# Will this change to a Trainium2 kernel pass its check?

The kernel runs 3 model parts in a row (loftr, citri, dsdec) on the 8 cores of one Trainium2 chip. It is written with Tile and Bass and kept as a source tree under src/, which a build step joins into one file. The check builds it, runs it in the instruction-level simulator with the race detector on, and compares the outputs with a reference. The source before the change passes.

## The change

~~~diff
--- a/src/citri/plan.py
+++ b/src/citri/plan.py
@@ -7,6 +7,6 @@
     "ident gb2 h3p hidp psend wup wdown wgate wupg wuk wukT lat0 lat1 lat2 latT "
 )
 DOWN = (
-    "ident y0o vc2 hid2 precv wdown yT ysum ysb wsq lat3 lat4 lat5 latT "
+    "ones5 ident y0o vc2 hid2 precv wdown yT ysum ysb wsq lat3 lat4 lat5 latT "
 )
 
--- a/src/common/arena.py
+++ b/src/common/arena.py
@@ -35,7 +35,7 @@
     ("qn", [128, 2, 48], BF), ("qr", [64, 2, 48], BF), ("qs", [128, 8, 10, 6], BF), ("qall", [128, 8, 10, 6], BF), ("qpad", [128, 5, 6, 32], BF),
     ("kvs", [48, 72], BF), ("kvall", [6, 8, 72], BF), ("latn", [6, 576], BF), ("lsq", [6, 4], F32), ("krt", [64, 6], BF),
     ("P", [96, 2, 513], BF), ("smx", [96, 2, 8], F32), ("PT", [128, 2, 4, 96], BF), ("pn", [96, 2, 6], BF), ("PTn", [6, 2, 96], BF), ("ctxT", [128, 4, 96], BF),
-    ("y2T", [128, 16, 48], BF), ("y2r", [48, 2048], BF), ("rotT", [64, 6, 513], BF),
+    ("y2T", [128, 16, 48], BF), *((f"y2r{q}", [48, 512], BF) for q in range(4)), ("rotT", [64, 6, 513], BF),
 ]
 PSEND = [("psend", [128, 8, 128], BF)]
 ACT3B = [
@@ -90,6 +90,7 @@
         for name, (offset, shape, dtype) in spots.items():
             setattr(self, name, nc.alloc_sbuf_tensor_at(name, shape, dtype, offset=offset))
         self.lat, self.wuv = [getattr(self, f"lat{b}") for b in range(6)], [getattr(self, f"wuv{b}") for b in range(4)]
+        self.y2r = [getattr(self, f"y2r{q}") for q in range(4)]
         self.bank = [nc.alloc_psum_tensor(f"bank{i}", [128, 512], F32) for i in range(BANKS)]
     def pick(self, names, banks):
         return [getattr(self, n)[:] for n in names.split()] + [self.bank[int(b)][:] for b in banks]
--- a/src/common/kernel.py
+++ b/src/common/kernel.py
@@ -7,7 +7,7 @@
 RING = 8
 SMALL = "gains taps citri dsdec edge x0 x1 loftr keys values issued latent"
 SECTIONS = "state dense pair down gate attend project mlp final"
-MARKS = "state gate kvs qs mixs os hid3 pair y0 rows0 y0r h3 parts rows1 y1"
+MARKS = "state gate kvs qs mixs os hid3 pair y0 rows0 y0r h3 parts rows1 y1 out0 out1 out2 out3"
 ROWS = "y0 y1 fs"
 class Kernel:
     def __init__(self, tc, ins, outs):
--- a/src/dsdec/final.py
+++ b/src/dsdec/final.py
@@ -14,14 +14,14 @@
     nc.vector.wait_ge(k.dve, n.dve)
     nc.vector.tensor_tensor(a.y2T[:, 0:2, :], a.fs[:].rearrange("p (i t) -> p i t", i=2), a.xn[:, 0:2, :], OP.add).then_inc(k.dve, 1)
     nc.vector.wait_ge(k.far.fs, arrivals(1))
-    for h, at in ((0, 2), (1, 8)):
-        end = 8 * h + 8
+    for q in range(4):
+        at, end = max(4 * q, 2), 4 * q + 4
         nc.vector.tensor_tensor(a.y2T[:, at:end, :], o[:, at:end, :], a.xn[:, at:end, :], OP.add).then_inc(k.dve, 1)
-    for h in range(2):
-        nc.tensor.wait_ge(k.dve, n.dve + h + 2)
-        transposes.turn(k, h, ((a.y2T[:, 8 * h + b, :], b * 128) for b in range(8))).then_inc(k.pe, 1)
-    for h, (engine, copy, sem) in enumerate(((nc.scalar, nc.scalar.copy, k.act), (nc.vector, nc.vector.tensor_copy, k.dve))):
-        engine.wait_ge(k.pe, n.pe + h + 1)
-        copy(a.y2r[:, h * 1024:h * 1024 + 1024], a.bf(h)[0:48, :]).then_inc(sem, 1)
-    return n._replace(pe=n.pe + 2, act=n.act + 1, dve=n.dve + 4)
+    for q in range(4):
+        nc.tensor.wait_ge(k.dve, n.dve + q + 2)
+        transposes.turn(k, q, ((a.y2T[:, 4 * q + b, :], b * 128) for b in range(4))).then_inc(k.pe, 1)
+        engine, copy = ((nc.scalar, nc.scalar.copy), (nc.vector, nc.vector.tensor_copy))[q % 2]
+        engine.wait_ge(k.pe, n.pe + q + 1)
+        copy(a.y2r[q][:], a.bf(q)[0:48, 0:512]).then_inc(getattr(k.mark, f"out{q}"), 1)
+    return n._replace(pe=n.pe + 4, dve=n.dve + 5)
 
--- a/src/dsdec/plan.py
+++ b/src/dsdec/plan.py
@@ -3,16 +3,16 @@
     "ident ones5 eps e2r sq sqb vc2 gl wex yT y0o y1T y1r x3f x3 x3q xg vc3 r3 r3c ones10 wq3 wkv qn qr turn wukT rot rotT wgate "
 )
 ATTEND = (
-    "ident eps qall qpad kvall latn lsq gc krt turn latT rotT P smx PT whose pn PTn lat0 lat1 lat2 lat3 lat4 lat5 ctxT wuv0 wuv1 wuv2 "
+    "ones5 ident eps qall qpad kvall latn lsq gc krt turn latT rotT P smx PT whose pn PTn lat0 lat1 lat2 lat3 lat4 lat5 ctxT wuv0 wuv1 wuv2 "
     "wuv3 wo3 wupg fall "
 )
 PROJECT = (
-    "wo3 mixall "
+    "ones5 wo3 mixall "
 )
 MLP = (
-    "oall x3 xn xnq vc3 xg2 ones11 eps r4 wgate wupg wdown3 gt ut tt "
+    "ones5 oall x3 xn xnq vc3 xg2 ones11 eps r4 wgate wupg wdown3 gt ut tt "
 )
 FINAL = (
-    "hidall wdown3 fall fs xn y2T y2r ident "
+    "ones5 hidall wdown3 fall fs xn y2T ident "
 )
 
--- a/src/schedule.py
+++ b/src/schedule.py
@@ -96,6 +96,7 @@
         n = down.own(k, n)
         n = gate.squeeze(k, n, k.mark.gate)
         n = cache.latents(k, n, 3, ((3, 4, 0), (5, 6, 0), (1, 2, 0)))
+        consts.warm(k, 7, 16)
         close(k, n, "down")
     return n
 def third(k, n):
@@ -105,7 +106,7 @@
         stream.run(k, plan3.WGATE, load3.third(k))
         n = gate.excite(k, n)
         n = o = out2.own(k, n)
-        consts.warm(k, 0, 16)
+        consts.warm(k, 0, 22)
         n = gate.forward(k, n)
         n = query3.norm(k, n)
         n = q = query3.project(k, n, k.mark.kvs)
@@ -145,6 +146,7 @@
             n = weights.turn(k, n, t, scaled[t])
         n = context.context(k, n)
         n = context.mix(k, n, k.mark.mixs)
+        consts.warm(k, 3, 24)
         close(k, n, "attend")
     return n
 def run(k):
@@ -164,8 +166,9 @@
     k.tc.no_sync_barrier()
     n = fourth(k, n)
     oproj3.gather_mix(k)
-    with section(k, "project", "4", plan3.PROJECT, ("os", 1, k.a.os[:])):
+    with section(k, "project", "34", plan3.PROJECT, ("os", 1, k.a.os[:])):
         n = oproj3.oproj(k, n, k.mark.os)
+        consts.warm(k, 3, 32)
         close(k, n, "project")
     oproj3.gather_o(k)
     stream.release(k)
@@ -174,17 +177,20 @@
         stream.run(k, plan3.WDOWN, load3.sixth(k))
         n = mlp3.norm(k, n)
         n = mlp3.gate(k, n, k.mark.hid3)
+        consts.warm(k, 5, 24)
         close(k, n, "mlp")
     with solo(k, "y1", k.y1[:, :], k.a.y1r[:]):
         rows.keep(k, out2.places(k, k.y1), k.own.y1)
         rows.landed(k, k.y1, k.far.y1, 2, (k.own.y1, 32), k.mark.y1)
     sent = mlp3.gather_hidden(k)
     rows.store(k, k.y1, k.outs[1], sent)
-    with section(k, "final", "014", plan3.FINAL):
+    with section(k, "final", "01234", plan3.FINAL, *((f"out{q}", 1, k.a.y2r[q][:]) for q in range(4))):
         n = d = down3.down(k, n)
         final.send(k, d)
         k.nc.gpsimd.wait_ge(k.sent.pair, 48)
+        consts.warm(k, 1, 30)
         n = final.total(k, n)
         close(k, n, "final")
-    k.nc.scalar.dma_start(out=k.outs[2][:, :], in_=k.a.y2r[:])
+    for q in range(4):
+        (k.nc.sync if q % 2 else k.nc.scalar).dma_start(out=k.outs[2][:, q * 512:q * 512 + 512], in_=k.a.y2r[q][:])
 
~~~

## Review

The change splits y2r into four tiles, adds warm-up work on several banks and new marks out0 to out3. This look opens src/schedule.py to see how sections, close and solo are ordered.

~~~text
$ cat -n src/schedule.py | sed -n '1,80p'
1	from src.citri import conv, down, gate, pair, up
2	from src.citri import load as load2
3	from src.citri import norm as norm2
4	from src.citri import out as out2
5	from src.citri import plan as plan2
6	from src.common import consts, rows, stream
7	from src.common.kernel import START
8	from src.common.sections import close, section, solo
9	from src.dsdec import cache, context, final, latent, scores, vectors, weights
10	from src.dsdec import down as down3
11	from src.dsdec import load as load3
12	from src.dsdec import mlp as mlp3
13	from src.dsdec import oproj as oproj3
14	from src.dsdec import plan as plan3
15	from src.dsdec import query as query3
16	from src.loftr import kv, load, mlp, norm, oproj, out, query, state
17	from src.loftr import plan as plan1
18	def first(k):
19	    with section(k, "state", "01234567", plan1.STATE, ("state", 4, k.a.ssend[:])):
20	        load.start(k)
21	        n = consts.fixed(k, START)
22	        k.nc.tensor.wait_ge(k.dve, 1)
23	        consts.warm(k, 3, 60)
24	        n = h = norm.first(k, n)
25	        n = p = kv.project(k, n, 0, h)
26	        n = h = norm.second(k, n)
27	        n = kv.counts(k, n)
28	        n = kv.activate(k, n, 0, p.pe)
29	        n = p = kv.project(k, n, 1, h)
30	        n = kv.activate(k, n, 1, p.pe)
31	        n = kv.state(k, n, k.mark.state)
32	        n = query.project(k, n)
33	        n = load2.taps(k, n)
34	        n = load2.columns(k, n)
35	        n = load.columns(k, n)
36	        n = consts.means(k, n)
37	        n = state.blank(k, n)
38	        consts.warm(k, 3, 24)
39	        close(k, n, "state")
40	    return n
41	def second(k, n):
42	    a = k.a
43	    with section(k, "dense", "01234567", plan1.DENSE + plan2.DENSE,
44	                 ("h3", 1, a.h3[:]), ("y0r", 1, a.y0r[:])):
45	        stream.behind(k, 1)
46	        n = vectors.columns(k, n)
47	        n = mlp.bias(k, n)
48	        n = norm2.bias(k, n)
49	        n = conv.diagonals(k, n, range(8))
50	        n = state.total(k, n)
51	        n = query.mix(k, n)
52	        n = o = oproj.run(k, n)
53	        n = mlp.norm(k, n)
54	        n = mlp.up(k, n)
55	        n = vectors.turn(k, n)
56	        n = mlp.down(k, n)
57	        stream.run(k, plan1.WMUP, load.weights(k, "w_mup", "w_mdown"))
58	        stream.run(k, plan2.WUP, load2.second(k, o.pe))
59	        n = conv.edges(k, n)
60	        load3.latent(k)
61	        n = c = conv.run(k, n)
62	        n = r = out.turn(k, n)
63	        n = vectors.blank(k, n)
64	        n = norm2.run(k, n, c.pe)
65	        k.nc.vector.wait_ge(k.dve, n.dve)
66	        k.nc.vector.nop().then_inc(k.mark.h3, 1)
67	        n = up.run(k, n, True)
68	        n = out.copy(k, n, r.pe)
69	        k.nc.vector.wait_ge(k.dve, n.dve)
70	        k.nc.vector.nop().then_inc(k.mark.y0r, 1)
71	        stream.run(k, plan3.WQ, load3.second(k))
72	        close(k, n, "dense")
73	    k.tc.no_sync_barrier()
74	    return n
75	def half(k, n):
76	    a = k.a
77	    pair.norm(k)
78	    with solo(k, "rows0", k.y0[:, :], a.y0r[:]):
79	        rows.send(k, out.places(k, k.y0), k.far.y0, k.sent.y0)
80	        k.nc.gpsimd.nop().then_inc(k.mark.rows0, 1)
~~~

These lines show the first two sections and that marks such as h3 and y0r are incremented after a vector wait; they did not show where marks are waited for. This look opens src/common/sections.py, named by the imports of src/schedule.py line 8. How do section, close and solo wait on marks, counts and tiles?

~~~text
$ cat -n src/common/sections.py | sed -n '1,80p'
1	CLOSERS = 4
2	def section(k, name, banks, names, *ready):
3	    done = {(getattr(k.fin, name), CLOSERS): k.a.pick(names, banks)} | {(getattr(k.mark, m), value): [tensor] for m, value, tensor in ready}
4	    return k.tc.tile_critical(name=name, done=done)
5	def solo(k, mark, *tensors):
6	    return k.tc.tile_critical(name=mark, done={(getattr(k.mark, mark), 1): list(tensors)})
7	def close(k, n, name):
8	    for engine, sem, count in ((k.nc.tensor, k.pe, n.pe), (k.nc.scalar, k.act, n.act), (k.nc.vector, k.dve, n.dve), (k.nc.gpsimd, k.pool, n.pool)):
9	        engine.wait_ge(sem, count)
10	        engine.nop().then_inc(getattr(k.fin, name), 1)
~~~

sections.py lines 2 to 10 showed that a section's done map ties fin to its named tensors and banks and each mark to one tensor, and that close waits four engine counts first. The open hazard is the warm banks against their live users. This look reads src/common/consts.py. Does warm wait or count ahead of its matmul's write of the bank?

~~~text
$ cat -n src/common/consts.py | sed -n '1,40p'
1	import concourse.bass as bass
2	import numpy as np
3	from src.common.ops import AF, OP
4	from src.loftr.config import ROWS
5	from src.common import transposes
6	def fixed(k, n):
7	    nc, a = k.nc, k.a
8	    for t, v in ((a.ones5[:], 1 / 512), (a.brow[:], 0.0), (a.e0[:], 0.0)):
9	        nc.vector.memset(t, v).then_inc(k.dve, 1)
10	    nc.vector.wait_ge(k.dve, n.dve + 3)
11	    for t, v in ((a.e0[0:1, :], 1.0), (a.eps[:, 0:1], 1e-5), (a.eps[:, 1:2], 1e-6)):
12	        nc.vector.memset(t, v).then_inc(k.dve, 1)
13	    nc.gpsimd.memset(a.ident[:], 0.0).then_inc(k.pool, 1)
14	    nc.gpsimd.wait_ge(k.pool, n.pool + 1)
15	    nc.gpsimd.affine_select(out=a.ident[:], in_=a.ident[:], compare_op=OP.not_equal, fill=1.0, base=0, pattern=[[-1, 128]], channel_multiplier=1).then_inc(k.pool, 1)
16	    return n._replace(dve=n.dve + 6, pool=n.pool + 2)
17	def means(k, n):
18	    for t, v in ((k.a.ones10[:], 1 / 1024), (k.a.ones11[:], 1 / 2048)):
19	        k.nc.vector.memset(t, v).then_inc(k.dve, 1)
20	    return n._replace(dve=n.dve + 2)
21	def warm(k, bank, count):
22	    for i in range(count):
23	        k.nc.tensor.matmul(k.a.f32(bank)[:, 0:128], k.a.ones5[:], k.a.ones5[:], start=True, stop=True)
24	def edges(k, engine, pid):
25	    table = np.ones((8, 128, 4), np.float32)
26	    own = np.zeros(256, np.float32)
27	    for first, count, before, after in ROWS:
28	        own[first + before:first + count - after] = 1
29	    table[:, :, 0], table[:, :, 1] = own[:128], own[128:]
30	    table[0, :, 2] = 0
31	    table[7, :, 3] = 0
32	    masks = k.nc.inline_tensor(table, name="masks")
33	    engine.dma_start(out=k.a.edge[:], in_=masks[bass.ds(pid, 1), :, :].rearrange("o p f -> (o p) f")).then_inc(k.small.edge, 16)
34	def rows(engine, sem, tile, vectors):
35	    at = 0
36	    for v in vectors:
37	        flat = v.rearrange("(r c) -> r c", c=128) if len(v.shape) == 1 else v.rearrange("j (b c) -> (j b) c", c=128)
38	        engine.dma_start(out=tile[at:at + flat.shape[0], :], in_=flat).then_inc(sem, 16)
39	        at += flat.shape[0]
40	def turn(k, n, rows, count, bank, out):
~~~

consts.py lines 21 to 23 showed that warm waits on nothing and counts nothing; each warm is a bare write of a bank's columns 0 to 127, so nothing in warm orders it behind an earlier reader of that bank on another engine. This look reads src/citri/down.py for the down section. Which banks does own use, and who reads bank 7?

~~~text
$ cat -n src/citri/down.py | sed -n '1,60p'
1	from src.citri.config import VEC
2	from src.citri.pair import HALF
3	from src.citri.plan import WDOWN
4	from src.common import stream
5	from src.common.gemm import block, product
6	from src.common.ops import OP
7	def partial(k, n):
8	    nc, a = k.nc, k.a
9	    nc.tensor.wait_ge(k.dve, n.dve)
10	    stream.wait(nc.tensor, k, WDOWN)
11	    for o in range(8):
12	        out = a.f32(4 + o % 4)[:, 0:128]
13	        if o >= 4:
14	            nc.tensor.wait_ge(k.act, n.act + o - 3)
15	        product(k, out, ((block(a.wdown, i, o), a.hidp[:, i, :], *[(k.act, n.act - 7 + i)] * (o == 0)) for i in range(8))).then_inc(k.pe, 1)
16	        nc.scalar.wait_ge(k.pe, n.pe + o + 1)
17	        nc.scalar.copy(a.psend[:, o, :], out).then_inc(k.act, 1)
18	    return n._replace(pe=n.pe + 8, act=n.act + 8)
19	def own(k, n):
20	    nc, a = k.nc, k.a
21	    for o in range(8):
22	        out = a.f32(o)[:, 0:128]
23	        product(k, out, ((block(a.wdown, i, o), a.hid2[:, i, :]) for i in range(8))).then_inc(k.pe, 1)
24	    nc.vector.wait_ge(k.pair.parts, HALF)
25	    for o in range(8):
26	        nc.vector.wait_ge(k.pe, n.pe + o + 1)
27	        bias = a.vc2[:, VEC["b_down"] + o:VEC["b_down"] + o + 1]
28	        nc.vector.scalar_tensor_tensor(a.yT[:, o, :], a.f32(o)[:, 0:128], bias, a.precv[:, o, :], OP.add, OP.add, accum_out=a.ysum[:, o:o + 1]).then_inc(k.dve, 1)
29	    return n._replace(pe=n.pe + 8, dve=n.dve + 8)
~~~

citri/down.py lines 25 to 28 showed vector reading bank 7 at its eighth add. Bank 7 in the down section also depends on the gate part, since src/schedule.py calls gate.squeeze there. This look reads src/citri/gate.py. Which banks does squeeze use, and who reads them after which count?

~~~text
$ cat -n src/citri/gate.py | sed -n '1,70p'
1	from src.citri.config import NEXT, VEC
2	from src.citri.plan import WEX, WSQ
3	from src.common import exchange, stream
4	from src.common.ops import AF, AX, OP, spread
5	from src.common.gemm import product
6	def squeeze(k, n, mark):
7	    nc, a = k.nc, k.a
8	    nc.gpsimd.wait_ge(k.pool, n.pool)
9	    nc.gpsimd.tensor_copy(a.e2s[:, 48:72].rearrange("p (b c) -> p b c", b=4), a.y0o[:, :, NEXT]).then_inc(mark, 1)
10	    nc.gpsimd.wait_ge(k.dve, n.dve)
11	    nc.gpsimd.tensor_copy(a.e2s[:, 0:48].rearrange("p (b c) -> p b c", b=8), a.yT[:, :, NEXT]).then_inc(mark, 1)
12	    nc.vector.wait_ge(k.dve, n.dve)
13	    nc.vector.tensor_copy(a.ysb[:], a.ysum[:]).then_inc(k.dve, 1)
14	    stream.wait(nc.tensor, k, WSQ)
15	    nc.tensor.wait_ge(k.dve, n.dve + 1)
16	    out = a.f32(0)[:, 0:1]
17	    product(k, out, ((a.wsq[:, i, :], a.ysb[:, i:i + 1]) for i in range(8))).then_inc(k.pe, 1)
18	    nc.vector.wait_ge(k.pe, n.pe + 1)
19	    nc.vector.tensor_copy(a.e2s[:, 72:73], out).then_inc(mark, 1)
20	    return n._replace(pe=n.pe + 1, dve=n.dve + 1)
21	def gather(k):
22	    exchange.broadcast(k.tc, (k.a.e2r[:], k.a.e2s[:], exchange.GATHER))
23	def excite(k, n):
24	    nc, a = k.nc, k.a
25	    nc.vector.tensor_reduce(a.sq[:, 0:1], a.e2r[:, :, 72], AX.X, OP.add).then_inc(k.dve, 1)
26	    nc.scalar.wait_ge(k.dve, n.dve + 1)
27	    nc.scalar.activation(out=a.sqb[:], in_=a.sq[:, 0:1], func=AF.Relu, scale=1 / 1024, bias=a.vc2[:, VEC["b_sq"]:VEC["b_sq"] + 1]).then_inc(k.act, 1)
28	    stream.wait(nc.tensor, k, WEX)
29	    nc.tensor.wait_ge(k.act, n.act + 1)
30	    for o in range(8):
31	        ins = nc.tensor.matmul(a.f32(1)[:, o:o + 1], a.wex[:, o * 128:o * 128 + 128], a.sqb[:], start=True, stop=True)
32	    ins.then_inc(k.pe, 1)
33	    nc.vector.wait_ge(k.pe, n.pe + 1)
34	    nc.vector.tensor_tensor(a.gl[:, 1, :], a.f32(1)[:, 0:8], a.vc2[:, VEC["b_ex"]:VEC["b_ex"] + 8], OP.add).then_inc(k.dve, 1)
35	    nc.scalar.wait_ge(k.dve, n.dve + 2)
36	    nc.scalar.activation(out=a.gl[:, 1, :], in_=a.gl[:, 1, :], func=AF.Tanh, scale=0.5).then_inc(k.act, 1)
37	    nc.scalar.preload_act_table_set("natural_log_exp_and_others")
38	    nc.vector.wait_ge(k.act, n.act + 2)
39	    nc.vector.scalar_tensor_tensor(a.gl[:, 2, :], a.gl[:, 1, :], 1.0, a.gl[:, 0, :], OP.add, OP.mult).then_inc(k.dve, 1)
40	    return n._replace(pe=n.pe + 1, act=n.act + 2, dve=n.dve + 3)
41	def forward(k, n):
42	    nc, a = k.nc, k.a
43	    y = a.e2r[:, :, 0:48].rearrange("p r (b c) -> p b r c", b=8)
44	    x = a.e2r[:, :, 48:72].rearrange("p r (b c) -> p b r c", b=4)
45	    t = a.x3f[:].rearrange("p b (r c) -> p b r c", r=8)
46	    out = a.x3[:].rearrange("p b (r c) -> p b r c", r=8)
47	    nc.vector.wait_ge(k.dve, n.dve)
48	    nc.vector.tensor_tensor(t, y, spread(spread(a.gl[:, 2, :], 2, 8), 3, 6), OP.mult).then_inc(k.dve, 1)
49	    nc.vector.wait_ge(k.dve, n.dve + 1)
50	    for h in range(2):
51	        nc.vector.tensor_tensor(out[:, 4 * h:4 * h + 4], t[:, 4 * h:4 * h + 4], x, OP.add).then_inc(k.dve, 1)
52	    return n._replace(dve=n.dve + 3)
~~~

gate.py line 15 makes the tensor engine wait for a later vector count; latents in the down section gets banks 3, 4, 5, 6, 1 and 2. Bank 7's warm is ordered. This look reads src/dsdec/context.py for the attend warm. Which waits there cover a reader of bank 3?

~~~text
$ cat -n src/dsdec/context.py | sed -n '1,60p'
1	from src.common import stream
2	from src.common.gemm import product
3	from src.dsdec.plan import WUV
4	def context(k, n):
5	    nc, a = k.nc, k.a
6	    for t in range(2):
7	        nc.tensor.wait_ge(k.dve if t else k.act, n.dve if t else n.act)
8	        for c in range(4):
9	            cols, at = slice(c * 128, c * 128 + 128), (c % 2) * 96 + t * 48
10	            bank = a.f32(c // 2)
11	            rows = a.PTn[:, t, :].rearrange("b (i h) -> b i h", i=3)[:, :, 0:16]
12	            nc.tensor.matmul(bank[:, at:at + 48], a.latn[:, cols], rows, start=t == 0 and c % 2 == 0, stop=False, skip_group_check=True)
13	            for i in range(3):
14	                for j in range(4):
15	                    ins = nc.tensor.matmul(bank[:, at + 16 * i:at + 16 * i + 16], a.lat[3 * t + i][:, j, cols], a.PT[:, t, j, 32 * i:32 * i + 16],
16	                                           start=False, stop=j == 3, skip_group_check=True)
17	            if t and c % 2:
18	                ins.then_inc(k.pe, 1)
19	    for h, (engine, copy, sem) in enumerate(((nc.scalar, nc.scalar.copy, k.act), (nc.vector, nc.vector.tensor_copy, k.dve))):
20	        engine.wait_ge(k.pe, n.pe + h + 1)
21	        copy(a.ctxT[:, 2 * h:2 * h + 2, :].rearrange("p c n -> p (c n)"), a.f32(h)[:, 0:192]).then_inc(sem, 1)
22	    return n._replace(pe=n.pe + 2, act=n.act + 1, dve=n.dve + 1)
23	def mix(k, n, mark):
24	    nc, a = k.nc, k.a
25	    for b in range(4):
26	        stream.wait(nc.tensor, k, WUV + b)
27	    nc.tensor.wait_ge(k.act, n.act)
28	    nc.tensor.wait_ge(k.dve, n.dve)
29	    for h in range(16):
30	        ins = product(k, a.f32(2)[:, h * 6:h * 6 + 6], ((a.wuv[c][:, h * 128:h * 128 + 128], a.ctxT[:, c, h:96:16]) for c in range(4)))
31	    ins.then_inc(k.pe, 1)
32	    nc.vector.wait_ge(k.pe, n.pe + 1)
33	    nc.vector.tensor_copy(a.mixs[:].rearrange("p h b -> p (h b)"), a.f32(2)[:, 0:96]).then_inc(mark, 1)
34	    return n._replace(pe=n.pe + 1)
~~~

context.py lines 27 to 33 showed that mix makes the tensor engine wait for all counted scalar and vector work and then uses bank 2, so that wait covers a counted reader of bank 3. This look reads src/dsdec/mlp.py. Who reads banks 2, 3 and 5 there, and does the warm on bank 5 come behind those reads?

~~~text
$ cat -n src/dsdec/mlp.py | sed -n '1,60p'
1	from src.common import exchange, stream
2	from src.common.gemm import block, product
3	from src.common.ops import AF, OP, spread
4	from src.dsdec.config import VEC
5	from src.dsdec.plan import WGATE, WUP
6	def norm(k, n):
7	    nc, a = k.nc, k.a
8	    o = a.oall[:].rearrange("p r (i t) -> p (r i) t", i=2)
9	    half = (slice(0, 8), slice(8, 16))
10	    for h in half:
11	        nc.vector.tensor_tensor(a.xn[:, h, :], a.x3[:], o[:, h, :], OP.add).then_inc(k.dve, 1)
12	    for i, h in enumerate(half):
13	        nc.scalar.wait_ge(k.dve, n.dve + i + 1)
14	        nc.scalar.activation(out=a.xnq[:, h, :], in_=a.xn[:, h, :], func=AF.Square).then_inc(k.act, 1)
15	        g = a.vc3[:, VEC["g_m"] + 8 * i:VEC["g_m"] + 8 * i + 8]
16	        nc.vector.wait_ge(k.dve, n.dve + i + 1)
17	        nc.vector.tensor_tensor(a.xg2[:, h, :], a.xn[:, h, :], spread(g, 2, 48), OP.mult).then_inc(k.dve, 1)
18	    product(k, a.f32(5)[:, 0:48], ((a.ones11[:], a.xnq[:, b, :], *[(k.act, n.act + b // 8 + 1)] * (b % 8 == 0)) for b in range(16))).then_inc(k.pe, 1)
19	    nc.scalar.wait_ge(k.pe, n.pe + 1)
20	    nc.scalar.activation(out=a.r4[:], in_=a.f32(5)[:, 0:48], func=AF.Ln, bias=a.eps[:, 1:2]).then_inc(k.act, 1)
21	    nc.scalar.wait_ge(k.act, n.act + 3)
22	    nc.scalar.activation(out=a.r4[:], in_=a.r4[:], func=AF.Exp, scale=-0.5).then_inc(k.act, 1)
23	    nc.scalar.preload_act_table_set("exp_and_others")
24	    return n._replace(pe=n.pe + 1, act=n.act + 4, dve=n.dve + 4)
25	def gate(k, n, mark):
26	    nc, a = k.nc, k.a
27	    for w, load, bank in ((a.wgate, WGATE, 2), (a.wupg, WUP, 3)):
28	        stream.wait(nc.tensor, k, load)
29	        for o in range(3):
30	            ins = product(k, a.f32(bank)[:, o * 48:o * 48 + 48], ((block(w, i, o), a.xg2[:, i, :], *[(k.dve, n.dve - 1 + i // 8)] * (i % 8 == 0)) for i in range(16)))
31	        ins.then_inc(k.pe, 1)
32	    nc.vector.wait_ge(k.act, n.act)
33	    for i, (out, bank) in enumerate(((a.gt, 2), (a.ut, 3))):
34	        nc.vector.wait_ge(k.pe, n.pe + i + 1)
35	        nc.vector.tensor_tensor(out[:], a.f32(bank)[:, 0:144].rearrange("p (o t) -> p o t", o=3), spread(a.r4[:], 1, 3), OP.mult).then_inc(k.dve, 1)
36	    nc.scalar.wait_ge(k.dve, n.dve + 1)
37	    nc.scalar.activation(out=a.tt[:], in_=a.gt[:], func=AF.Tanh, scale=0.5).then_inc(k.act, 1)
38	    nc.vector.wait_ge(k.act, n.act + 1)
39	    nc.vector.scalar_tensor_tensor(a.tt[:], a.tt[:], 1.0, a.gt[:], OP.add, OP.mult).then_inc(k.dve, 1)
40	    nc.vector.wait_ge(k.dve, n.dve + 3)
41	    nc.vector.scalar_tensor_tensor(a.hid3[:], a.tt[:], 0.5, a.ut[:], OP.mult, OP.mult).then_inc(mark, 1)
42	    return n._replace(pe=n.pe + 2, act=n.act + 1, dve=n.dve + 3)
43	def gather_hidden(k):
44	    return exchange.broadcast(k.tc, (k.a.hidall[:], k.a.hid3[:].rearrange("p o t -> p (o t)"), exchange.GATHER))
~~~

mlp.py lines 19 and 20 showed scalar reading bank 5 columns 0 to 47 and counting k.act; lines 28 to 30 showed the tensor engine then waiting for k.dve and stream loads, and line 32's k.act wait stands on vector. Warm on bank 5 looks unordered. Does product or stream.wait add any wait, and on which semaphores?

~~~text
$ grep -rnE 'wait_ge|^def |then_inc|for .* in ' src/common
src/common/cores.py:6:def broadcast(tc, *moves):
src/common/cores.py:7:    with tc.collective(replica_groups=EVERY, shared_outs=[dst for dst, _, _ in moves], sems=len(moves)) as cc:
src/common/cores.py:8:        incs = [cc.remote_dma_broadcast_einops(dst, src, remote_sem=recv, **pattern) for (dst, src, pattern), recv in zip(moves, cc.sems)]
src/common/cores.py:9:        for (dst, _, _), recv, inc in zip(moves, cc.sems, incs):
src/common/cores.py:13:def target(arm, rank, arms):
src/common/cores.py:16:ARMS = [ArmIdentity(k, n=CHIP_ARMS) for k in range(CHIP_ARMS)]
src/common/cores.py:17:BY_CORE = {arm.logical: arm for arm in ARMS}
src/common/cores.py:18:def target(arm, rank):
src/common/cores.py:21:def engines(arm, rank=0):
src/common/cores.py:23:def arrivals(count):
src/common/cores.py:24:    (total,) = {sum(engines(BY_CORE[c + r]) for r in range(1, 8)) for c in range(0, CHIP_ARMS, 8)}
src/common/arena.py:4:def lay(base, *items):
src/common/arena.py:6:    for name, shape, dtype in items:
src/common/arena.py:8:        for n in shape[1:]:
src/common/arena.py:52:W3B = [(f"wuv{b}", [128, 2048], BF) for b in range(4)]
src/common/arena.py:56:OWN = [("wq3", [128, 16, 384], BF), ("wsq", [128, 8, 128], BF), ("wex", [128, 1024], BF), *((f"lat{b}", [128, 4, 512], BF) for b in range(6)), ("rot", [128, 6, 4, 64], BF),
src/common/arena.py:59:def plan():
src/common/arena.py:88:        0 and print({k: v - BASE for k, v in marks.items()}, "room", END - BASE)
src/common/arena.py:90:        for name, (offset, shape, dtype) in spots.items():
src/common/arena.py:92:        self.lat, self.wuv = [getattr(self, f"lat{b}") for b in range(6)], [getattr(self, f"wuv{b}") for b in range(4)]
src/common/arena.py:93:        self.bank = [nc.alloc_psum_tensor(f"bank{i}", [128, 512], F32) for i in range(BANKS)]
src/common/arena.py:95:        return [getattr(self, n)[:] for n in names.split()] + [self.bank[int(b)][:] for b in banks]
src/common/sections.py:2:def section(k, name, banks, names, *ready):
src/common/sections.py:3:    done = {(getattr(k.fin, name), CLOSERS): k.a.pick(names, banks)} | {(getattr(k.mark, m), value): [tensor] for m, value, tensor in ready}
src/common/sections.py:5:def solo(k, mark, *tensors):
src/common/sections.py:7:def close(k, n, name):
src/common/sections.py:8:    for engine, sem, count in ((k.nc.tensor, k.pe, n.pe), (k.nc.scalar, k.act, n.act), (k.nc.vector, k.dve, n.dve), (k.nc.gpsimd, k.pool, n.pool)):
src/common/sections.py:9:        engine.wait_ge(sem, count)
src/common/sections.py:10:        engine.nop().then_inc(getattr(k.fin, name), 1)
src/common/gemm.py:1:def product(k, out, pieces, start=True, stop=True, shared=False):
src/common/gemm.py:3:    for i, (w, x, *waits) in enumerate(pieces):
src/common/gemm.py:4:        for sem, value in waits:
src/common/gemm.py:5:            k.nc.tensor.wait_ge(sem, value)
src/common/gemm.py:8:def block(w, i, o, size=128):
src/common/stream.py:2:def run(k, first, loads):
src/common/stream.py:4:    for i, (out, src, credits) in enumerate(loads, first):
src/common/stream.py:6:            sp.wait_ge(k.ring[i % RING], 16 * (i // RING))
src/common/stream.py:7:        for sem, value in credits:
src/common/stream.py:8:            sp.wait_ge(sem, value)
src/common/stream.py:9:        sp.dma_start(out=out, in_=src).then_inc(k.ring[i % RING], 16)
(140 lines in all)
~~~

The grep showed gemm.py lines 3 to 5 waiting just on the pairs handed in, which mlp.py line 30 gives as k.dve, and stream.run making sp wait on credits. This look reads src/common/stream.py. Does stream.wait, release or behind put a wait for k.act in front of the tensor engine?

~~~text
$ cat -n src/common/stream.py | sed -n '1,40p'
1	from src.common.kernel import RING
2	def run(k, first, loads):
3	    sp = k.nc.sync
4	    for i, (out, src, credits) in enumerate(loads, first):
5	        if i >= RING:
6	            sp.wait_ge(k.ring[i % RING], 16 * (i // RING))
7	        for sem, value in credits:
8	            sp.wait_ge(sem, value)
9	        sp.dma_start(out=out, in_=src).then_inc(k.ring[i % RING], 16)
10	def landed(k, i):
11	    return k.ring[i % RING], 16 * (i // RING + 1)
12	def wait(engine, k, i):
13	    engine.wait_ge(*landed(k, i))
14	def release(k):
15	    k.tc.no_sync_barrier()
16	    k.nc.gpsimd.nop().then_inc(k.go, 1)
17	    k.tc.no_sync_barrier()
18	def behind(k, i):
19	    k.nc.sync.wait_ge(k.go, i)
~~~

stream.py lines 12 and 13 wait just for ring semaphores. The wait for loads matters too, since a load that is credited behind the norm could order the tensor engine after the scalar read. This look searches src/dsdec/load.py for the loads that fill wgate and wupg.

~~~text
$ grep -rnE 'WGATE|WUP\b|WDOWN|def (third|fourth|sixth)|credits|wupg|wgate|k\.act|k\.pe|k\.dve' src/dsdec/load.py
13:def third(k):
14:    return [columns_of(k, k.a.wgate, "gate")]
15:def fourth(k):
16:    return [*(values(k, b) for b in range(4)), (k.a.wo3[:], k.ins["dsdec_w_o"].rearrange("(b p) c -> p b c", p=128), ()), columns_of(k, k.a.wupg, "up")]
17:def sixth(k):
~~~

The attend warm on bank 3 needs the readers of bank 3 in that section to be counted on k.act or k.dve, since context.py lines 27 and 28 wait for those counts. This look reads src/dsdec/weights.py. Which engines read bank 3, and which count do they raise?

~~~text
$ cat -n src/dsdec/weights.py | sed -n '1,60p'
1	from src.common import softmax, transposes
2	from src.common.ops import OP
3	from src.dsdec.config import NEW, PAST, SCALE, SPANS
4	from src.dsdec.scores import spans
5	def shift(k, n, t, pe):
6	    return softmax.shift(k, n, spans(k, t), k.a.smx[:, t, :], SCALE, pe)
7	def powers(k, n, t, dve):
8	    return softmax.powers(k, n, spans(k, t), [k.a.P[:, t, at:at + m] for at, m in SPANS[::-1]], k.a.smx[:, t, :], SCALE, dve)
9	def divide(k, n, t, act):
10	    return softmax.divide(k, n, k.a.P[:, t, :], k.a.smx[:, t, :], act)
11	def new(k, n, t):
12	    k.nc.vector.wait_ge(k.dve, n.dve)
13	    k.nc.vector.tensor_tensor(k.a.pn[:, t, :], k.a.whose[:, t, :], k.a.P[:, t, NEW:NEW + 1].broadcast_to([96, 6]), OP.mult).then_inc(k.dve, 1)
14	    return n._replace(dve=n.dve + 1)
15	def turn(k, n, t, dve):
16	    nc, a = k.nc, k.a
17	    bank = a.bf(2 + t)
18	    nc.tensor.wait_ge(k.dve, dve)
19	    transposes.turn(k, 2 + t, [(a.P[:, t, at:at + 128], j * 96) for j, at in enumerate(PAST)] + [(a.pn[:, t, :], 384)]).then_inc(k.pe, 1)
20	    engine, copy, sem = ((nc.scalar, nc.scalar.copy, k.act), (nc.vector, nc.vector.tensor_copy, k.dve))[t]
21	    engine.wait_ge(k.pe, n.pe + 1)
22	    copy(a.PT[:, t].rearrange("p j c -> p (j c)"), bank[:, 0:384]).then_inc(sem, 1)
23	    copy(a.PTn[:, t, :], bank[0:6, 384:480]).then_inc(sem, 1)
24	    return n._replace(pe=n.pe + 1, **({"dve": n.dve + 2} if t else {"act": n.act + 2}))
~~~

The weights and context lines order bank 3's counted readers before the attend warm; the k.act waits of mlp.py line 18 reach only norm's two squares, and nothing read makes the tensor engine wait for the Ln's k.act count ahead of bank 5's warm. Does the check on the changed kernel report that pair of accesses?

## Verdict

1. The change adds bare PE matmuls (consts.py 21-23: no wait, no count) directly before close in down, attend, project and mlp, before final.total in final, and six more to the warm within gate, and splits y2r into four tiles with marks.
2. Down, bank 7: the vector reads (down.py 25-28) precede gate.py 15's PE wait; latents use other banks. Bank 7 is closed.
3. Attend, bank 3: the counted vector copies (weights.py 20-23) precede PE's wait at context.py 27-28. Bank 3 is closed.
4. Mlp, bank 5, weighs most: scalar's Ln reads columns 0-47 (mlp.py 20) and counts k.act. Afterwards PE waits only for ring loads and norm's k.dve counts (28-30), which do not depend on Ln; the k.act wait is vector's (32). Before, PE wrote bank 5 no more in this section, and fin ordered later sections. Now warm(k, 5, 24) overwrites columns 0-127 ahead of close's waits. The read and the write are unordered: data race.

Forecast: data race.

## The check

~~~text
tile_stack_loftr_citri_dsdec.py: 49 modules, 1559 lines
E   concourse.bass_interp.WorkerRaceCondition: Worker process crashed during simulation: 1 (exit code 1), 2 (exit code 1), 3 (exit code 1), 4 (exit code 1), 5 (exit code 1), 6 (exit code 1), 7 (exit code 1), 8 (exit code 1)
E   Worker 1 raised bass_rust.PsumBankConflict: PSUM bank conflict (core 0): PE WRITE(bank5) and the earlier Activation READ(bank5) both use PSUM bank 5, partitions 0-31, and nothing orders them: the earlier instruction is Activation instruction #125 and engine PE is only synchronized with Activation instructions through #124. Two engines may not access one 2048-byte PSUM bank within the same 32-partition quadrant at the same time, reads included and whether or not their bytes overlap (here partitions 0-127 on Activation and 0-127 on PE): the bank is one single-ported RAM per partition and the hardware does not arbitrate. On trn2 the NEFF runs to completion and NRT reports TRAINIUM_NC_ERROR_TYPE_PSUM_COLLISION (NRT_EXEC_COMPLETED_WITH_ERR, code 1004), a colliding read can return corrupted data and a colliding Activation or DVE write is mostly dropped; measured for every pairing of a PE write, an Activation read or write and a DVE read or write in one block, clean across quadrants and across banks. Order the two with a semaphore wait, or put them on different banks. (neuron-cc's sched
E   Prior Instruction I-4688 : ACT Activation wait:S[fin_attend]>=4 out=[dt.float32@timed_kernel/r4_199_set:[[48, 128], [1, 48]]] in=[dt.float32@bank5_set:[[512, 128], [1, 48]], dt.float32@timed_kernel/eps_100_set+1:[[2, 128], [1, 1]], 1, 0] func=ActivationFunctionType.Ln  update:S[at_act]++1 layer=timed_kernel
E   Current Instruction I-4813 :  PE Matmult out=[dt.float32@bank5_set:[[512, 128], [1, 128]]] in=[dt.bfloat16@timed_kernel/ones5_95_set:[[128, 128], [1, 128]], dt.bfloat16@timed_kernel/ones5_95_set:[[128, 128], [1, 128]]] start_tensor_calc=True stop_tensor_calc=True tile_size=(128, 128) tile_position=(0, 0)  layer=timed_kernel
E   Prior READ AP: PhysicalAccessPattern(ap=[[512, 128], [1, 48]], offset=0, dtype=dt.float32, dynamic_ap_info=None, memref='bank5', memsetref='bank5_set', shape_register=None, bass_ap=None)
E   Current WRITE AP: PhysicalAccessPattern(ap=[[512, 128], [1, 128]], offset=0, dtype=dt.float32, dynamic_ap_info=None, memref='bank5', memsetref='bank5_set', shape_register=None, bass_ap=None)
E   Prior Instruction Traceback:
E     File "test_sim_stack_loftr_citri_dsdec.py", line 1161, in test_tile_stack_loftr_citri_dsdec
E       _rtest()
E     File "test_sim_stack_loftr_citri_dsdec.py", line 867, in test_tile_stack_loftr_citri_dsdec
E       _ret = tile_stack_loftr_citri_dsdec_kernel(tc, ins, outs)
E     File "src/main.py:9, in tile_stack_loftr_citri_dsdec_kernel
E       schedule__run(common_kernel__Kernel(tc, ins, outs))
E     File "src/schedule.py:178, in schedule__run
E       n = dsdec_mlp__norm(k, n)
E     File "src/dsdec/mlp.py:20, in dsdec_mlp__norm
E       nc.scalar.activation(out=a.r4[:], in_=a.f32(5)[:, 0:48], func=common_ops__AF.Ln, bias=a.eps[:, 1:2]).then_inc(k.act, 1)
E   Current Instruction Traceback:
E     File "test_sim_stack_loftr_citri_dsdec.py", line 1161, in test_tile_stack_loftr_citri_dsdec
E       _rtest()
E     File "test_sim_stack_loftr_citri_dsdec.py", line 867, in test_tile_stack_loftr_citri_dsdec
E       _ret = tile_stack_loftr_citri_dsdec_kernel(tc, ins, outs)
E     File "src/main.py:9, in tile_stack_loftr_citri_dsdec_kernel
E       schedule__run(common_kernel__Kernel(tc, ins, outs))
E     File "src/schedule.py:180, in schedule__run
E       common_consts__warm(k, 5, 24)
E     File "src/common/consts.py:23, in common_consts__warm
E       k.nc.tensor.matmul(k.a.f32(bank)[:, 0:128], k.a.ones5[:], k.a.ones5[:], start=True, stop=True)
E   (The other workers' errors are in this exception's `raised`, and on stderr.)
1 failed
~~~

## Finding the cause

The check answered yes: it reported the pair on bank 5, the scalar Ln of src/dsdec/mlp.py line 20 against the warm matmul of src/schedule.py line 180. This patch makes the tensor engine wait for norm's scalar count ahead of that warm. Does the kernel then pass?

PsumBankConflict names a PE write of bank5, columns 0 to 127, against an earlier Activation read of bank5 with nothing that orders the two: PE is synchronized with Activation through #124, and the read is #125. The read is the Ln of src/dsdec/mlp.py line 20, which takes the mean from bank 5 and raises k.act. In mlp3.gate the tensor engine waits for the two ring loads (line 28) and norm's k.dve counts (line 30), which the Ln does not precede; the k.act wait of line 32 is on vector. The change's consts.warm(k, 5, 24) (src/schedule.py line 180) then writes bank 5 through consts.py line 23 without a wait, and ahead of close's waits. That added line set the conflict off.

~~~diff
--- a/src/schedule.py
+++ b/src/schedule.py
@@ -175,8 +175,9 @@
     with section(k, "mlp", "235", plan3.MLP, ("hid3", 1, k.a.hid3[:])):
         stream.behind(k, 4)
         stream.run(k, plan3.WDOWN, load3.sixth(k))
-        n = mlp3.norm(k, n)
+        n = r = mlp3.norm(k, n)
         n = mlp3.gate(k, n, k.mark.hid3)
+        k.nc.tensor.wait_ge(k.act, r.act)
         consts.warm(k, 5, 24)
         close(k, n, "mlp")
     with solo(k, "y1", k.y1[:, :], k.a.y1r[:]):
~~~

The bank 5 conflict should go away, because r.act is reached after the Ln and the Exp of norm, and neither waits for the later matmuls of gate. The check likely passes; the order of the two y2r stores on the sync queue is the part not followed.

~~~text
tile_stack_loftr_citri_dsdec.py: 49 modules, 1560 lines
Relative error of output 0 in the simulator: 2.718e-03
Relative error of output 1 in the simulator: 3.253e-03
Relative error of output 2 in the simulator: 4.538e-03
1 passed
~~~

The fix was run again with one part left out at a time (lines of the changed kernel):
- src/schedule.py:178: needed; without it: E   NameError: name 'r' is not defined
- src/schedule.py:180: needed; without it: E   concourse.bass_interp.WorkerRaceCondition: Worker process crashed during simulation: 1 (exit code 1), 2 (exit code 1), 3 (exit code 1), 4 (exit code 1), 5 (exit code 1), 6 (exit code 1), 7 (exit c

## Why

The change adds consts.warm(k, 5, 24) after mlp3.gate in src/schedule.py; its matmuls write bank 5, columns 0 to 127, with no wait. In src/dsdec/mlp.py line 20 the scalar engine reads columns 0 to 47 of bank 5 for the Ln into r4 and raises k.act. After that read's matmuls, the tensor engine waits in gate only for ring loads and k.dve counts of norm, none of which follows from the Ln. The check reported PsumBankConflict on this pair. With a tensor wait for k.act at r.act before the warm the kernel passed; without it WorkerRaceCondition returned, its pair cut off in the print. In these runs the mlp section failed when the added write of bank 5 had no wait covering the scalar read, and held with that wait or, before the change, without that write.

Read before the verdict: src/schedule.py:1-80, src/common/sections.py:1-80, src/common/consts.py:1-40, src/citri/down.py:1-60, src/citri/gate.py:1-70, src/dsdec/context.py:1-60, src/dsdec/mlp.py:1-60, src/common/stream.py:1-40, src/dsdec/weights.py:1-60.
